# Will this change to a Trainium2 kernel pass its check?

The kernel runs 3 model parts in a row (electra, cnx2, lstm) on the 8 cores of one Trainium2 chip. It is written with Tile and Bass and kept as a source tree under src/, which a build step joins into one file. The check builds it, runs it in the instruction-level simulator with the race detector on, and compares the outputs with a reference. The source before the change passes.

## The change

~~~diff
--- a/src/cnx2/loads.py
+++ b/src/cnx2/loads.py
@@ -5,8 +5,8 @@
 from src.cnx2.config import D, HALF, KT, MT, TAPS
 class Block:
     pass
-def load(env, b):
-    w, I, add = Block(), lambda n: env.ins[f"cnx2_{n}{b}"], env.stream.add
+def load(env, b, w):
+    I, add = lambda n: env.ins[f"cnx2_{n}{b}"], env.stream.add
     w.up, w.down, w.up_tiles = [], [], []
     def up(k):
         t = env.tile(f"c_wup{b}{k}", [128, 2, HALF], BF16)
@@ -22,12 +22,11 @@
         add(partial(up, k))
     for k in range(0, MT, 4):
         add(partial(down, k))
-    return w
-def vectors(env, b, w):
+def vectors(env, b, w, queue):
     I = lambda n: env.ins[f"cnx2_{n}{b}"]
     parts = [("taps", I("taps").rearrange("j d -> (j d)"))] + [(n, I(n)) for n in ("grn", "g_a", "b_a", "b_down", "ls", "b_up")]
     w.rows = Rows(env, f"c_rows{b}", parts)
-    env.stream.load(w.rows.loads(), queue=env.nc.gpsimd)
+    env.stream.load(w.rows.loads(), queue=queue)
 def columns(env, b, w):
     w.rows.columns(env.tile(f"c_cols{b}", [128, 128], F32), plan.VECS)
     w.bl = env.tile(f"c_bl{b}", [128, KT], F32)
--- a/src/electra/loads.py
+++ b/src/electra/loads.py
@@ -1,5 +1,4 @@
 from functools import partial
-from concourse import bass
 from src.common.consts import BF16, F32
 from src.common.vecs import Rows
 from src.electra import plan
@@ -36,10 +35,6 @@
         w.wup.append(t[:])
         w.up_tiles.append(t)
         load([(t, t[:], I("w_up")[128 * k:128 * k + 128, :])])
-    pid = pool.partition_id()
-    w.xr = env.tile("e_xr", [OWN, D], BF16)
-    load([(w.xr, w.xr[0:LOW, :], I("x")[bass.ds(pid * LOW, LOW), :]), (w.xr, w.xr[LOW:OWN, :], I("x")[bass.ds(pid * HIGH + SPLIT, HIGH), :])], queue=pool)
-    env.c.per_core(env.stream, pool, pid)
     down = I("w_down").rearrange("(k p) n -> p k n", p=128)
     def down_tiles(k):
         t = env.tile(f"e_wdn{k}", [128, 4, D], BF16)
@@ -47,6 +42,17 @@
         return [(t, t[:], down[:, k:k + 4, :])]
     for k in range(0, HT, 4):
         add(partial(down_tiles, k))
+def own_rows(env, w):
+    w.xr = env.tile("e_xr", [OWN, D], BF16)
+    def routes(r):
+        pieces, at = [(w.xr[0:LOW, :], w.x[r // 4][LOW * (r % 4):LOW * (r % 4) + LOW, :])], LOW
+        row, end = SPLIT + HIGH * r, SPLIT + HIGH * (r + 1)
+        while row < end:
+            n = min(end, row // 128 * 128 + 128) - row
+            pieces.append((w.xr[at:at + n, :], w.x[row // 128][row % 128:row % 128 + n, :]))
+            row, at = row + n, at + n
+        return [(r, pieces)]
+    env.ex.send(routes, lambda r: [w.xr[:]])
 def vectors(env, w):
     nc = env.nc
     w.rows.columns(env.tile("e_cols", [128, 128], F32), plan.VECS)
--- a/src/lstm/loads.py
+++ b/src/lstm/loads.py
@@ -12,30 +12,30 @@
     cols = [bass.ds(pid * OWN + D * g, OWN) for g in range(GATES)]
     w_in = I("w_in").rearrange("(k p) n -> p k n", p=128)
     back = I("w_back").rearrange("(r n) c -> r n c", r=8)
-    head, tail = back[:, 0:A, :].rearrange("r p n -> p r n"), back[:, A:OWN, :].rearrange("r (k p) n -> k r p n", p=16)
+    head, tail = back[:, 0:A, :].rearrange("r p n -> p r n"), back[:, A:OWN, :]
     def first():
         w.h0, w.c0 = env.tile("l_start", [SEQ, D], BF16), env.tile("l_c0", [SEQ, OWN], BF16)
         return [(w.h0, w.h0[:], I("h0")[:, :]), (w.c0, w.c0[:], I("c0")[:, bass.ds(pid * OWN, OWN)])]
+    def vectors():
+        w.rows = Rows(env, "l_rows", [("b_in", I("b_in")[0:6 * 128])] + [(n, I(n)) for n in ("b_o", "b_mup", "b_mdown", "g_m", "b_m")])
+        t, bias = w.rows.t, I("b_in").rearrange("(g n) -> g n", g=GATES)
+        return [(t, t[0:4, :], bias[:, bass.ds(pid * OWN, A)]),
+                (t, t[4:6, :].rearrange("q (h c) -> q h c", h=2), bias.rearrange("(q h) n -> q h n", h=2)[:, :, bass.ds(pid * OWN + A, B)]),
+                *w.rows.loads(skip=("b_in",))]
     def tiles(n, out, k):
         t = env.tile(f"l_w{n}{k}", [128, 4, GATES, OWN], BF16)
         out += [t[:, i, :, :] for i in range(4)]
         w.tiles[n].append(t)
         if n == "b" and k >= KA:
-            return [(t, t[:, i, g, :], tail[i][:, :, c]) for i in range(4) for g, c in enumerate(cols)]
+            return [(t, t[:, :, g, :], tail[:, :, c]) for g, c in enumerate(cols)]
         return [(t, t[:, :, g, :], (w_in if n == "i" else head)[:, k:k + 4, c]) for g, c in enumerate(cols)]
+    env.c.per_core(env.stream, env.nc.sync, pid)
     add(first)
+    add(vectors)
     for n, out in (("i", w.wi), ("b", w.wb)):
         for k in range(0, KT, 4):
             add(partial(tiles, n, out, k))
     return w
-def vectors(env, w):
-    I, pool = lambda n: env.ins["lstm_" + n], env.nc.gpsimd
-    pid = pool.partition_id()
-    w.rows = Rows(env, "l_rows", [("b_in", I("b_in")[0:6 * 128])] + [(n, I(n)) for n in ("b_o", "b_mup", "b_mdown", "g_m", "b_m")])
-    t, bias = w.rows.t, I("b_in").rearrange("(g n) -> g n", g=GATES)
-    env.stream.load([(t, t[0:4, :], bias[:, bass.ds(pid * OWN, A)]),
-                     (t, t[4:6, :].rearrange("q (h c) -> q h c", h=2), bias.rearrange("(q h) n -> q h n", h=2)[:, :, bass.ds(pid * OWN + A, B)]),
-                     *w.rows.loads(skip=("b_in",))], queue=pool)
 def post(env, w):
     I, add = lambda n: env.ins["lstm_" + n], env.stream.add
     w.up, w.down = [], []
@@ -44,8 +44,7 @@
         if not tail:
             w.o = env.tile("l_wo", [128, KA, OWN], BF16), env.tile("l_wot", [128, KT - KA, OWN], BF16)
             return [(w.o[0], w.o[0][:], w_o[:, 0:A, :].rearrange("r p c -> p r c"))]
-        rest = w_o[:, A:OWN, :].rearrange("r (k p) c -> k r p c", p=16)
-        return [(w.o[1], w.o[1][:, k, :], rest[k]) for k in range(KT - KA)]
+        return [(w.o[1], w.o[1][:], w_o[:, A:OWN, :])]
     def up_tiles(k):
         t = env.tile(f"l_wup{k}", [128, 4, HOWN], BF16)
         w.up += [t[:, i, :] for i in range(4)]
--- a/src/lstm/recur.py
+++ b/src/lstm/recur.py
@@ -38,16 +38,19 @@
     def warm(self, n):
         self.env.fill.warm(n, plan.WARM)
 BEHIND = {4: [(0, "project")], 6: [(0, "norm")], 7: [(0, "up", 0), (0, "up", 1)], 8: [(0, "up", 2), (0, "down", 0)],
-          9: [(0, "down", 1), (0, "down", 2)], 10: [(1, "project")], 11: [(0, "fold")]}
-TAIL = [(2, "project"), (1, "norm"), (0, "warm", 6), (2, "norm"), (2, "up", 0), (2, "up", 1), (2, "up", 2), (2, "down", 0), (2, "down", 1), (2, "down", 2),
-        (1, "up", 0), (1, "up", 1), (1, "up", 2), (1, "down", 0), (1, "down", 1), (1, "down", 2), (0, "store"), (2, "fold"), (1, "fold"), (2, "store"), (1, "store")]
+          9: [(0, "down", 1), (0, "down", 2)], 10: [(1, "project")], 11: [(1, "norm")]}
+TAIL = [(2, "project"), (1, "up", 0), (1, "up", 1), (1, "up", 2), (1, "down", 0), (1, "down", 1), (1, "down", 2), (2, "norm"), (2, "up", 0), (2, "up", 1),
+        (2, "up", 2), (2, "down", 0), (2, "down", 1), (2, "down", 2), (0, "fold"), (1, "fold"), (0, "store"), (2, "fold"), (1, "store"), (2, "store")]
+TURNS = {0: (32, 128), 2: (128, 192), 4: (192, 256), 6: (256, 320), 8: (320, 384)}
 WARM = 3
 def first(env, w, s0):
     now = gates.Gates(env, 0)
     now.bias(w)
     now.state(w, 0, s0[:])
     return now
-def run(env, w, now, xk, cell, buf):
+def run(env, w, now, x, cell, buf):
+    xk = x.t
+    x.turn(0, SEQ)
     batches, steps = [Behind(env, w, xk, buf, b) for b in range(len(BATCHES))], Steps(env, cell)
     for i in range(STEPS):
         if i == 0:
@@ -58,6 +61,8 @@
         env.stream.go(1, begun=(steps.begun, steps.n))
         prev = buf.trail[:, :, SEQ * i:SEQ * i + SEQ]
         share(env, h, prev)
+        if i in TURNS:
+            x.turn(*TURNS[i])
         if i == 0:
             now.drive(w, xk, step=1)
         if i % 2 == 0 and i + 2 < STEPS:
--- a/src/lstm/share.py
+++ b/src/lstm/share.py
@@ -1,6 +1,6 @@
 from src.lstm.config import KA, KT
 from src.lstm.step import UP
 def share(env, h, dst):
-    env.ex.gather([(dst[:, KA:KT, :], h[UP, 1, :], "R (k p) f -> S (R p) k f", {"k": KT - KA}),
+    env.ex.gather([(dst[:, KA:KT, :], h[UP, 1, :], "R (p k) f -> S (R p) k f", {"k": KT - KA}),
                    (dst[:, 0:KA, :], h[:, 0, :], "R p f -> S p R f", {})], [dst])
 
--- a/src/lstm/start.py
+++ b/src/lstm/start.py
@@ -7,7 +7,7 @@
     hp, s0, cell = env.tile("l_startp", [SEQ, KT * 128], BF16), env.tile("l_s0", [128, KT, SEQ], BF16), env.tile("l_cell", [128, 2, SEQ], F32)
     h = w.h0[:].rearrange("s (r n) -> s r n", r=8)
     nc.gpsimd.tensor_copy(out=hp[:, 0:KA * A].rearrange("s (r p) -> s r p", p=A), in_=h[:, :, 0:A])
-    nc.gpsimd.tensor_copy(out=hp[:, KA * A:].rearrange("s (k r p) -> s k r p", r=8, p=16), in_=h[:, :, A:OWN].rearrange("s r (k p) -> s k r p", p=16))
+    nc.gpsimd.tensor_copy(out=hp[:, KA * A:].rearrange("s (k r p) -> s k r p", r=8, p=16), in_=h[:, :, A:OWN].rearrange("s r (p k) -> s k r p", p=16))
     tp = env.bank(plan.START, [128, KT, SEQ], BF16, "l_h0tp")
     transposes(nc, tp, hp[:], SEQ, KT, eye)
     nc.vector.tensor_copy(out=s0[:], in_=tp[:])
@@ -17,9 +17,9 @@
     nc.vector.tensor_copy(out=cell[:, 0, :], in_=tp[:, 0, :])
     nc.vector.tensor_copy(out=cell[B:128, 1, :], in_=tp[B:128, 1, :])
     return s0, cell
-def by_feature(env, xT):
-    xk, nc = env.tile("l_xk", [128, XT, TOKENS], BF16), env.nc
-    for lo, hi, copy in ((0, 32, nc.vector.tensor_copy), (32, 96, nc.vector.tensor_copy), (96, 192, nc.vector.tensor_copy), (192, 384, nc.gpsimd.tensor_copy)):
-        copy(out=xk[:, :, lo:hi].rearrange("p k t -> p t k"), in_=xT[:, lo:hi, :])
-    return xk
+class ByFeature:
+    def __init__(self, env, xT):
+        self.nc, self.xT, self.t = env.nc, xT, env.tile("l_xk", [128, XT, TOKENS], BF16)
+    def turn(self, lo, hi):
+        self.nc.vector.tensor_copy(out=self.t[:, :, lo:hi].rearrange("p k t -> p t k"), in_=self.xT[:, lo:hi, :])
 
--- a/src/schedule.py
+++ b/src/schedule.py
@@ -13,11 +13,14 @@
 EXP, SQRT, SIGMOID = (getattr(mybir.ActivationFunctionType, n) for n in ("Exp", "Sqrt", "Sigmoid"))
 def electra(env, w, wc, sh):
     env.fill.warm(14, e_plan.WARM)
-    mixed = mix.mix(env, w, *attend.queries(env, w))
+    queries = attend.queries(env, w)
+    e_loads.own_rows(env, w)
+    mixed = mix.mix(env, w, *queries)
     mix.to_tokens(env, mixed, sh.mixK)
+    wl = l_loads.gates(env)
     env.preload(SQRT)
     e_loads.vectors(env, w)
-    c_loads.vectors(env, 1, wc[1])
+    c_loads.vectors(env, 1, wc[1], env.nc.gpsimd)
     c_loads.columns(env, 0, wc[0])
     c_loads.diagonals(env, 0, wc[0])
     env.fill("dve", 20)
@@ -27,6 +30,7 @@
     window.fill(env, yT, sh.win)
     e_hand.collect(env, e_hand.rows(env, w, v, rn), sh.lo, sh.hi)
     env.fill.warm(14, e_plan.WARM)
+    return wl
 def block(env, b, blocks, win, x, sh):
     w = blocks[b]
     h = conv.norm(env, b, w, conv.conv(env, b, w, win))
@@ -50,15 +54,15 @@
     env.fill.warm(16, c_plan.WARM)
     win = window.next_window(env, x, sh.po[0], sh.pr[0])
     window.keep(env, x, sh.pr[0])
-    l_loads.vectors(env, wl)
+    env.c.selectors()
     x = block(env, 1, w, win, x, sh)
     window.add_own(env, x, sh.po[1])
     down.merge(env, sh.po[1], sh.pr[1], halo=False)
     s0, cell = start.start(env, wl)
     env.preload(SIGMOID)
     x2 = window.output(env, x, sh.pr[1])
-    env.stream.go()
     l_loads.post(env, wl)
+    env.stream.go(2)
     c_hand.publish(env, x2, sh.xT)
     l_loads.split(env, wl)
     return x2, s0, cell
@@ -70,16 +74,15 @@
         env.fill = Fill(env)
         env.c = Consts(nc, arena)
         env.preload(EXP)
-        we = e_loads.first(env)
+        we, wc = e_loads.first(env), [c_loads.Block() for _ in range(2)]
+        c_loads.vectors(env, 0, wc[0], nc.scalar)
         sh = Shared(env)
         with exchange.opened(tc, sh.all(), 12) as env.ex:
             e_loads.second(env, we)
-            wc = [c_loads.load(env, b) for b in range(2)]
-            c_loads.vectors(env, 0, wc[0])
+            for b in range(2):
+                c_loads.load(env, b, wc[b])
             env.stream.go(5)
-            electra(env, we, wc, sh)
-            wl = l_loads.gates(env)
-            env.c.selectors()
+            wl = electra(env, we, wc, sh)
             x2, s0, cell = cnx2(env, wc, wl, sh)
             c_hand.collect(env, c_hand.rows(env, x2), sh.y1c)
             now = recur.first(env, wl, s0)
@@ -89,5 +92,5 @@
             c_hand.store(env, sh.y1c)
         buf = recur.Buffers(env)
         with exchange.opened(tc, buf.all(), 24) as env.ex:
-            recur.run(env, wl, now, start.by_feature(env, sh.xT), cell, buf)
+            recur.run(env, wl, now, start.ByFeature(env, sh.xT), cell, buf)
 
~~~

## Review

The diff moves loads, per-core constants, the e_xr fetch and the by-feature copies. Starting from src/schedule.py: in what order do tiles, stream calls and exchanges occur before the change, and what surrounds each hunk?

~~~text
$ cat -n src/schedule.py | sed -n '1,80p'
1	from concourse import mybir
2	from src.cnx2 import conv, down, grn, hand as c_hand, loads as c_loads, up, window
3	from src.common import exchange
4	from src.common.arena import Arena
5	from src.common.consts import Consts, SLOTS
6	from src.common.env import Env
7	from src.common.fill import Fill
8	from src.common.stream import Stream
9	from src.electra import attend, ffn, hand as e_hand, loads as e_loads, mix, plan as e_plan, proj
10	from src.cnx2 import plan as c_plan
11	from src.lstm import loads as l_loads, plan as l_plan, recur, start
12	from src.shared import Shared
13	EXP, SQRT, SIGMOID = (getattr(mybir.ActivationFunctionType, n) for n in ("Exp", "Sqrt", "Sigmoid"))
14	def electra(env, w, wc, sh):
15	    env.fill.warm(14, e_plan.WARM)
16	    mixed = mix.mix(env, w, *attend.queries(env, w))
17	    mix.to_tokens(env, mixed, sh.mixK)
18	    env.preload(SQRT)
19	    e_loads.vectors(env, w)
20	    c_loads.vectors(env, 1, wc[1])
21	    c_loads.columns(env, 0, wc[0])
22	    c_loads.diagonals(env, 0, wc[0])
23	    env.fill("dve", 20)
24	    env.fill.warm(14, e_plan.WARM)
25	    x1T, x1 = proj.attention_output(env, w, sh.mixK)
26	    yT, v, rn = e_hand.finish(env, w, ffn.up(env, w, x1T), x1)
27	    window.fill(env, yT, sh.win)
28	    e_hand.collect(env, e_hand.rows(env, w, v, rn), sh.lo, sh.hi)
29	    env.fill.warm(14, e_plan.WARM)
30	def block(env, b, blocks, win, x, sh):
31	    w = blocks[b]
32	    h = conv.norm(env, b, w, conv.conv(env, b, w, win))
33	    x = window.residual(env, b, w, x if b else window.turned(x), halo=b == 0)
34	    hid, ss = up.up(env, b, w, h)
35	    grn.share(env, ss, sh.ss[b])
36	    if b == 0:
37	        c_loads.columns(env, 1, blocks[1])
38	        c_loads.diagonals(env, 1, blocks[1])
39	    env.fill("dve", 12)
40	    env.fill.warm(20, c_plan.WARM)
41	    grn.scale(env, hid, grn.factor(env, b, w, sh.ss[b]))
42	    env.fill("dve", 14)
43	    down.down(env, b, w, hid, sh.po[b])
44	    return x
45	def cnx2(env, w, wl, sh):
46	    x = block(env, 0, w, window.by_feature(env, sh.win), sh.win, sh)
47	    window.add_own(env, x, sh.po[0])
48	    down.merge(env, sh.po[0], sh.pr[0], halo=True)
49	    env.fill("dve")
50	    env.fill.warm(16, c_plan.WARM)
51	    win = window.next_window(env, x, sh.po[0], sh.pr[0])
52	    window.keep(env, x, sh.pr[0])
53	    l_loads.vectors(env, wl)
54	    x = block(env, 1, w, win, x, sh)
55	    window.add_own(env, x, sh.po[1])
56	    down.merge(env, sh.po[1], sh.pr[1], halo=False)
57	    s0, cell = start.start(env, wl)
58	    env.preload(SIGMOID)
59	    x2 = window.output(env, x, sh.pr[1])
60	    env.stream.go()
61	    l_loads.post(env, wl)
62	    c_hand.publish(env, x2, sh.xT)
63	    l_loads.split(env, wl)
64	    return x2, s0, cell
65	def run(tc, ins, outs):
66	    nc = tc.nc
67	    with tc.sbuf_pool(name="arena", bufs=1) as sbuf, tc.psum_pool(name="banks", bufs=1) as psum, tc.manual_schedule():
68	        arena = Arena(sbuf, psum, [*SLOTS, *e_plan.SLOTS, *c_plan.SLOTS, *l_plan.SLOTS])
69	        env = Env(tc, nc, ins, outs, arena, Stream(tc))
70	        env.fill = Fill(env)
71	        env.c = Consts(nc, arena)
72	        env.preload(EXP)
73	        we = e_loads.first(env)
74	        sh = Shared(env)
75	        with exchange.opened(tc, sh.all(), 12) as env.ex:
76	            e_loads.second(env, we)
77	            wc = [c_loads.load(env, b) for b in range(2)]
78	            c_loads.vectors(env, 0, wc[0])
79	            env.stream.go(5)
80	            electra(env, we, wc, sh)
~~~

src/schedule.py showed one Arena of SLOTS from consts and three plans, Consts, Stream and exchange.opened with 12. From its imports: how does src/common/arena.py place a named tile, what happens when two names share bytes, and is there an order check?

~~~text
$ cat -n src/common/arena.py | sed -n '1,60p'
1	from dataclasses import dataclass
2	STAGES = ("load", "attend", "mix", "proj", "ffn", "hand", "conv0", "up0", "down0", "conv1", "up1", "down1", "pass", "recur", "tail", "end")
3	ALIGN, LIMIT = 64, 208 * 1024
4	BANK = 2048
5	@dataclass(frozen=True)
6	class Slot:
7	    name: str
8	    nbytes: int
9	    first: str
10	    last: str
11	    @property
12	    def life(self):
13	        return STAGES.index(self.first), STAGES.index(self.last)
14	def place(slots):
15	    placed, where = [], {}
16	    for s in slots:
17	        assert s.name not in where, f"two slots {s.name}"
18	        a, b = s.life
19	        size = -(-s.nbytes // ALIGN) * ALIGN
20	        busy = sorted((o, o + n) for o, n, (x, y) in placed if x <= b and a <= y)
21	        at = 0
22	        for lo, hi in busy:
23	            if at + size <= lo:
24	                break
25	            at = max(at, hi)
26	        assert at + size <= LIMIT, f"{s.name}: no room for {size} bytes from {s.first} to {s.last}"
27	        placed.append((at, size, (a, b)))
28	        where[s.name] = at
29	    return where
30	class Arena:
31	    def __init__(self, sbuf, psum, slots):
32	        self.sbuf, self.psum = sbuf, psum
33	        self.slots = {s.name: s for s in slots}
34	        self.where = place(slots)
35	        self.n_banks = 0
36	    def tile(self, name, shape, dtype):
37	        n = nbytes(shape, dtype)
38	        assert n <= self.slots[name].nbytes, f"{name}: {n} bytes in a slot of {self.slots[name].nbytes}"
39	        return self.sbuf.tile(list(shape), dtype, name=name, tag=name, offset=self.where[name])
40	    def bank(self, bank, shape, dtype, name):
41	        assert nbytes(shape, dtype) + bank * BANK <= 8 * BANK, name
42	        self.n_banks += 1
43	        return self.psum.tile(list(shape), dtype, name=name, tag=f"{name}_{self.n_banks}", offset=bank * BANK)
44	def nbytes(shape, dtype):
45	    n = 2 if "16" in str(dtype) else 4
46	    for d in shape[1:]:
47	        n *= d
48	    return n
~~~

src/common/arena.py lines 20-26 reuse bytes by declared stage lives, so a tile touched outside its life may share memory. Following that name Slot: what lives and sizes do all tiles have, including e_xr, c_rows0, l_start, l_rows, l_wi, l_wb and l_xk?

~~~text
$ grep -rnE 'Slot\(|SLOTS|\("[a-z_0-9]+", .*"(load|attend|mix|proj|ffn|hand|conv0|up0|down0|conv1|up1|down1|pass|recur|tail|end)"' src
src/electra/plan.py:3:SLOTS = [
src/electra/plan.py:4:    *(Slot(f"e_in{a}", 1024, "load", "attend") for a in range(TT)),
src/electra/plan.py:5:    Slot("e_wqk", 1024, "load", "attend"), Slot("e_wv", 512, "load", "attend"), Slot("e_first", 256, "load", "attend"),
src/electra/plan.py:6:    Slot("e_xT", 5120, "load", "attend"),
src/electra/plan.py:7:    Slot("e_rows", 256, "load", "ffn"), Slot("e_cols", 512, "load", "hand"),
src/electra/plan.py:8:    Slot("e_mixK", 640, "load", "proj"),
src/electra/plan.py:9:    Slot("e_y0lo", 2048, "load", "recur"), Slot("e_y0hi", 4096, "load", "recur"),
src/electra/plan.py:10:    Slot("e_xr", 1024, "load", "proj"), Slot("e_wo", 4096, "load", "proj"),
src/electra/plan.py:11:    *(Slot(f"e_wup{k}", 4096, "load", "ffn") for k in range(4)), *(Slot(f"e_wdn{k}", 4096, "load", "ffn") for k in range(0, 16, 4)),
src/electra/plan.py:12:    *(Slot(f"e_s{n}", 1024, "load", "hand") for n in ("g_a", "b_a", "g_m", "b_m")),
src/electra/plan.py:13:    Slot("e_qT", 1280, "attend", "mix"), Slot("e_kT", 1280, "attend", "mix"), Slot("e_val", 640, "attend", "mix"),
src/electra/plan.py:14:    *(Slot(f"e_p{a}", 1280, "attend", "mix") for a in range(TT)),
src/electra/plan.py:15:    Slot("e_pT", 6400, "attend", "mix"), Slot("e_sm", 64, "attend", "mix"),
src/electra/plan.py:16:    Slot("e_mix", 1280, "mix", "proj"),
src/electra/plan.py:17:    Slot("e_v1", 2048, "proj", "ffn"), Slot("e_z1", 1024, "proj", "ffn"), Slot("e_x1T", 640, "proj", "ffn"),
src/electra/plan.py:18:    Slot("e_x1", 2048, "proj", "ffn"), Slot("e_n1", 64, "proj", "ffn"),
src/electra/plan.py:19:    Slot("e_hid", 2560, "ffn", "ffn"),
src/electra/plan.py:20:    Slot("e_v2", 2048, "hand", "conv0"), Slot("e_z2", 1024, "hand", "conv0"), Slot("e_yT", 640, "hand", "conv0"),
src/electra/plan.py:21:    Slot("e_zf", 2048, "hand", "conv0"), Slot("e_y0", 1024, "hand", "up0"), Slot("e_n2", 64, "hand", "conv0"),
src/cnx2/plan.py:2:SLOTS = [Slot("c_win0", 832, "load", "down0"), Slot("c_xT", 4608, "load", "pass"), Slot("c_y1c", 6144, "load", "recur")]
src/cnx2/plan.py:4:    SLOTS += [
src/cnx2/plan.py:5:        Slot(f"c_ssall{_b}", 384, "load", f"down{_b}"),
src/cnx2/plan.py:6:        Slot(f"c_po{_b}", 1248, "load", f"down{_b}"), Slot(f"c_pr{_b}", 1248, "load", f"down{_b}"),
src/cnx2/plan.py:7:        *(Slot(f"c_wup{_b}{k}", 6144, "load", f"up{_b}") for k in range(0, 6, 2)), *(Slot(f"c_wdn{_b}{k}", 6144, "load", f"down{_b}") for k in range(0, 12, 4)),
src/cnx2/plan.py:8:        Slot(f"c_rows{_b}", 256, "load", f"up{_b}"),
src/cnx2/plan.py:9:        Slot(f"c_cols{_b}", 512, "load", f"down{_b}"), Slot(f"c_bl{_b}", 32, "load", f"down{_b}"),
src/cnx2/plan.py:10:        Slot(f"c_diag{_b}", 10752, "load", f"conv{_b}"),
src/cnx2/plan.py:11:        Slot(f"c_n{_b}", 128, f"conv{_b}", f"conv{_b}"), Slot(f"c_z{_b}", 1536, f"conv{_b}", f"conv{_b}"),
src/cnx2/plan.py:12:        Slot(f"c_h{_b}", 1152, f"conv{_b}", f"up{_b}"), Slot(f"c_hid{_b}", 2304, f"up{_b}", f"down{_b}"),
src/cnx2/plan.py:13:        Slot(f"c_sq{_b}", 2304, f"up{_b}", f"up{_b}"), Slot(f"c_ss{_b}", 64, f"up{_b}", f"down{_b}"),
src/cnx2/plan.py:14:        Slot(f"c_g{_b}", 384, f"up{_b}", f"down{_b}"),
src/cnx2/plan.py:15:        Slot(f"c_x{_b}", 2496, f"conv{_b}", "down1"),
src/cnx2/plan.py:17:SLOTS += [Slot("c_wink", 832, "hand", "conv0"), Slot("c_win1", 1248, "down0", "conv1"), Slot("c_x2", 1152, "down1", "recur"), Slot("c_y1", 1536, "pass", "recur")]
src/schedule.py:5:from src.common.consts import Consts, SLOTS
src/schedule.py:68:        arena = Arena(sbuf, psum, [*SLOTS, *e_plan.SLOTS, *c_plan.SLOTS, *l_plan.SLOTS])
src/common/arena.py:2:STAGES = ("load", "attend", "mix", "proj", "ffn", "hand", "conv0", "up0", "down0", "conv1", "up1", "down1", "pass", "recur", "tail", "end")
src/common/consts.py:9:SLOTS = [Slot("ones", 1024, "load", "end"), Slot("eye", 256, "load", "end"), Slot("ones_f", 512, "load", "end"),
src/common/consts.py:10:         Slot("core", 160, "load", "end"), Slot("small", 64, "load", "end"), Slot("rows01", 64, "load", "end")]
src/lstm/gates.py:4:SLOTS = ((0, 1), (2, 3, 4), (5,))
src/lstm/gates.py:14:            for i, c in enumerate(SLOTS[b]):
(58 lines in all)
~~~

The list showed e_xr load to proj, c_rows0 load to up0, and c_xT of 4608 bytes load to pass in src/cnx2/plan.py line 2, though the new turn reads sh.xT up to step 8. The 40 lines ended before the l_ slots. Which l_ slots are declared, with which lives?

~~~text
$ grep -rnE . src/lstm/plan.py
1:from src.common.arena import Slot
2:from src.lstm.config import BATCHES
3:SLOTS = [
4:    *(Slot(f"l_w{n}{k}", 6144, "conv0", "recur") for n in "ib" for k in (0, 4, 8)), Slot("l_wiB", 6144, "up1", "recur"), Slot("l_wbB", 6144, "up1", "recur"),
5:    Slot("l_rows", 256, "conv0", "tail"), Slot("l_cols", 512, "conv0", "tail"),
6:    Slot("l_start", 3072, "conv0", "pass"), Slot("l_startp", 3072, "conv0", "pass"), Slot("l_c0", 384, "conv0", "pass"),
7:    Slot("l_s0", 768, "conv0", "recur"), Slot("l_cell", 256, "conv0", "recur"),
8:    Slot("l_wo", 3072, "pass", "tail"), Slot("l_wot", 1536, "pass", "tail"), *(Slot(f"l_wup{k}", 3072, "pass", "tail") for k in (0, 4, 8)), *(Slot(f"l_wdn{k}", 3072, "pass", "tail") for k in range(3)),
9:    Slot("l_wg", 9216, "up1", "tail"), Slot("l_bg", 64, "up1", "tail"),
10:    Slot("l_selv", 4608, "pass", "pass"), Slot("l_sel", 2304, "pass", "tail"),
11:    Slot("l_xk", 4608, "pass", "tail"), Slot("l_trail", 9216, "pass", "tail"),
12:    *(Slot(f"l_a{i}", 768, "recur", "recur") for i in range(2)), *(Slot(f"l_t{i}", 1024, "recur", "recur") for i in range(2)),
13:    *(Slot(f"l_h{i}", 128, "recur", "recur") for i in range(2)),
14:]
15:for _b in range(len(BATCHES)):
16:    SLOTS += [Slot(f"l_x{_b}", 3072, "pass", "tail"), Slot(f"l_xst{_b}", 192, "pass", "tail"), Slot(f"l_got{_b}", 3072, "pass", "tail"),
17:              Slot(f"l_out{_b}", 3072, "pass", "tail")]
18:for _b in range(2):
19:    SLOTS += [Slot(f"l_xo{_b}", 384, "recur", "tail"), Slot(f"l_xos{_b}", 64, "recur", "tail"), Slot(f"l_n{_b}", 64, "recur", "tail"),
20:              Slot(f"l_z{_b}", 3072, "recur", "tail"), Slot(f"l_zT{_b}", 3072, "recur", "tail"), Slot(f"l_hid{_b}", 768, "recur", "tail"),
21:              Slot(f"l_part{_b}", 3072, "recur", "tail"), Slot(f"l_y{_b}", 3072, "recur", "tail")]
22:GATE_BANKS = ((0, 1, 2), (3, 4, 5))
23:POST = ((6, 7), (6, 7), (2, 3))
24:LAST, WARM = (1, 4, 5), 0
25:START, VECS = 6, 7
~~~

src/lstm/plan.py lines 12-13 start l_a, l_t and l_h in recur and lines 18-21 start l_xo, l_z, l_zT, l_part and l_y there, after the declared life of c_xT. src/common/consts.py holds the first slots and per_core. What precedes the placement, and what do per_core and selectors write and need?

~~~text
$ cat -n src/common/consts.py | sed -n '1,60p'
1	import numpy as np
2	from concourse import bass, mybir
3	from src.common.arena import Slot
4	BF16, F32 = mybir.dt.bfloat16, mybir.dt.float32
5	N_CORES = 8
6	ALU = mybir.AluOpType
7	HALF0, HALF1, SEL_OFF, RANK, LEFT, RIGHT = range(6)
8	ROWS01, CORE_COLS = 8, 40
9	SLOTS = [Slot("ones", 1024, "load", "end"), Slot("eye", 256, "load", "end"), Slot("ones_f", 512, "load", "end"),
10	         Slot("core", 160, "load", "end"), Slot("small", 64, "load", "end"), Slot("rows01", 64, "load", "end")]
11	def core_table():
12	    t = np.zeros((N_CORES, 128, CORE_COLS), np.float32)
13	    p, j = np.arange(128)[:, None], np.arange(16)[None, :]
14	    for r in range(N_CORES):
15	        t[r, :, HALF0] = 1.0 - r % 2
16	        t[r, :, HALF1] = r % 2
17	        t[r, :, SEL_OFF] = 192.0 * (r % 4)
18	        t[r, :, RANK] = r
19	        t[r, :, LEFT] = float(r >= 2)
20	        t[r, :, RIGHT] = float(r < 6)
21	        t[r, :, ROWS01:ROWS01 + 16] = p == 16 * r + j
22	        t[r, :, ROWS01 + 16:ROWS01 + 32] = p % 16 == j
23	    return t
24	class Consts:
25	    def __init__(self, nc, arena):
26	        self.nc, self.arena = nc, arena
27	        ones = arena.tile("ones", [128, 512], BF16)
28	        nc.vector.memset(ones[:], 1.0)
29	        self.ones = ones
30	        self.eye = arena.tile("eye", [128, 128], BF16)
31	        nc.gpsimd.affine_select(out=self.eye[:], in_=ones[:, 0:128], pattern=[[-1, 128]], compare_op=ALU.is_equal,
32	                                fill=0.0, base=0, channel_multiplier=1)
33	        self.small = arena.tile("small", [128, 8], F32)
34	        for at, value in ((0, -0.5), (1, 1e-5), (2, 1e-6)):
35	            nc.vector.memset(self.small[:, at:at + 1], value)
36	        self.ones_f = arena.tile("ones_f", [128, 128], F32)
37	        nc.vector.memset(self.ones_f[:], 1.0)
38	    def per_core(self, stream, queue, pid):
39	        self.core = self.arena.tile("core", [128, CORE_COLS], F32)
40	        table = self.nc.inline_tensor(core_table(), name="core_table")
41	        stream.load([(self.core, self.core[:], table[bass.ds(pid, 1), :, :].rearrange("o p c -> (o p) c"))], queue=queue)
42	        self.rows01 = self.arena.tile("rows01", [128, 32], BF16)
43	    def selectors(self):
44	        self.nc.gpsimd.tensor_copy(out=self.rows01[:], in_=self.core[:, ROWS01:CORE_COLS])
45	    def rows_of(self, T):
46	        assert T == 128
47	        return self.rows01[:, 0:16], self.rows01[:, 16:32]
48	    def scalar(self, col, rows=128):
49	        return self.core[0:rows, col:col + 1]
50	    def minus_half(self, rows):
51	        return self.small[0:rows, 0:1]
52	    def eps(self, value, rows):
53	        return self.small[0:rows, {1e-5: 1, 1e-6: 2}[value]:][:, 0:1]
~~~

In src/common/consts.py the selectors need core, loaded by per_core. First fit through the plans likely puts l_zT0 on 79744-82816 and c_xT on 80576-85184, so turn and l_zT0 may share bytes. Following the plan names l_z and l_x, in which file and line is each l_ tile allocated, and what is TT?

~~~text
$ grep -rnE 'tile\(f?"l_|TT =|TT,|xT\b.*(tile|Tile)|^(SEQ|TOKENS|XT|STEPS|BATCHES|KA|KT|A|B|OWN|D|GATES|BATCH)\b.*=' src
src/electra/mix.py:12:        self.pT, self.sm = env.tile("e_pT", [128, TT, TOKENS], BF16), env.tile("e_sm", [128, 16], F32)
src/electra/mix.py:29:        tp = self.env.bank(plan.TURN[a % 2], [128, TT, 128], BF16, f"e_ptp{a}")
src/electra/mix.py:30:        transposes(nc, tp, self.p[a][:], 128, TT, self.env.c.eye)
src/electra/config.py:1:TOKENS, D, HEADS, E, HID = 640, 512, 8, 64, 2048
src/electra/config.py:2:KT, HT, TT = D // 128, HID // 128, TOKENS // 128
src/electra/config.py:4:OWN = LOW + HIGH
src/electra/attend.py:14:    xT = env.tile("e_xT", [128, KT, TOKENS], BF16)
src/electra/attend.py:33:    val, vp = env.tile("e_val", [128, TT, E], BF16), env.bank(plan.V, [128, TT, E], F32, "e_vp")
src/cnx2/config.py:1:TOKENS, D, HID, TAPS, BLOCKS = 384, 768, 3072, 7, 2
src/cnx2/config.py:2:KT = D // 128
src/lstm/recur.py:12:        self.trail = env.tile("l_trail", [128, KT, TOKENS], BF16)
src/lstm/recur.py:13:        self.x, self.got, self.out = ([env.tile(f"l_{t}{b}", [T, D], BF16) for b in n] for t in ("x", "got", "out"))
src/lstm/recur.py:14:        self.stats = [env.tile(f"l_xst{b}", [T, 8, 6], F32) for b in n]
src/lstm/step.py:14:        a, t, h = env.tile(f"l_a{b}", [128, 6, SEQ], F32), env.tile(f"l_t{b}", [128, 8, SEQ], F32), env.tile(f"l_h{b}", [128, 2, SEQ], BF16)
src/lstm/config.py:1:STEPS, SEQ, D, HID = 12, 32, 1536, 3072
src/lstm/config.py:2:TOKENS, X = STEPS * SEQ, 768
src/lstm/config.py:3:KT, XT = D // 128, X // 128
src/lstm/config.py:4:OWN, HOWN = D // 8, HID // 8
src/lstm/config.py:9:GATES = 4
src/lstm/config.py:10:A, B = 128, 64
src/lstm/config.py:11:KA = 8
src/lstm/config.py:12:BATCHES = ((0, 4), (4, 8), (8, 12))
src/lstm/start.py:7:    hp, s0, cell = env.tile("l_startp", [SEQ, KT * 128], BF16), env.tile("l_s0", [128, KT, SEQ], BF16), env.tile("l_cell", [128, 2, SEQ], F32)
src/lstm/start.py:21:    xk, nc = env.tile("l_xk", [128, XT, TOKENS], BF16), env.nc
src/lstm/mlp.py:8:    rn = RowNorm(nc, env.c, env.tile(f"l_n{b % 2}", [128, 16], F32), T, EPS)
src/lstm/mlp.py:10:    z, zT = env.tile(f"l_z{b % 2}", [128, D], BF16), env.tile(f"l_zT{b % 2}", [128, KT, T], BF16)
src/lstm/mlp.py:22:        self.hid, self.part = env.tile(f"l_hid{b % 2}", [128, HT, T], BF16), env.tile(f"l_part{b % 2}", [128, D], BF16)
src/lstm/fold.py:10:    out = env.tile(f"l_y{b % 2}", [N, D], BF16)
src/lstm/loads.py:17:        w.h0, w.c0 = env.tile("l_start", [SEQ, D], BF16), env.tile("l_c0", [SEQ, OWN], BF16)
src/lstm/loads.py:20:        t = env.tile(f"l_w{n}{k}", [128, 4, GATES, OWN], BF16)
src/lstm/loads.py:45:            w.o = env.tile("l_wo", [128, KA, OWN], BF16), env.tile("l_wot", [128, KT - KA, OWN], BF16)
src/lstm/loads.py:50:        t = env.tile(f"l_wup{k}", [128, 4, HOWN], BF16)
src/lstm/loads.py:54:        t = env.tile(f"l_wdn{k}", [128, D], BF16)
src/lstm/loads.py:64:    w.wiB, w.wbB = (env.tile(f"l_w{n}B", [128, KT, GATES * B], BF16) for n in "ib")
src/lstm/loads.py:69:    v, w.sel = env.tile("l_selv", [128, XT, OWN], F32), env.tile("l_sel", [128, XT, OWN], BF16)
src/lstm/loads.py:74:    w.rows.columns(env.tile("l_cols", [128, 128], F32), plan.VECS)
src/lstm/loads.py:75:    w.wg, w.bg = env.tile("l_wg", [128, KT, HOWN], BF16), env.tile("l_bg", [128, 16], F32)
src/lstm/out.py:14:    xo, st = env.tile(f"l_xo{b % 2}", [128, OWN], BF16), env.tile(f"l_xos{b % 2}", [128, 6], F32)
~~~

The diff for src/lstm/recur.py adds turns at steps 0, 2, 4, 6 and 8 beside BEHIND work. The same placement question carries on here: in which order within a step do the turns, the background batches and stream.go stand?

~~~text
$ cat -n src/lstm/recur.py | sed -n '1,80p'
1	from functools import partial
2	from concourse import mybir
3	from src.common.consts import BF16, F32
4	from src.lstm import fold, gates, loads, mlp, out, plan
5	from src.lstm.share import share
6	from src.lstm.step import BANKS, Steps
7	from src.lstm.config import BATCHES, D, KT, SEQ, STEPS, T, TOKENS
8	SQRT = mybir.ActivationFunctionType.Sqrt
9	class Buffers:
10	    def __init__(self, env):
11	        n = range(len(BATCHES))
12	        self.trail = env.tile("l_trail", [128, KT, TOKENS], BF16)
13	        self.x, self.got, self.out = ([env.tile(f"l_{t}{b}", [T, D], BF16) for b in n] for t in ("x", "got", "out"))
14	        self.stats = [env.tile(f"l_xst{b}", [T, 8, 6], F32) for b in n]
15	        for t in self.out:
16	            env.nc.gpsimd.memset(t[:], 0.0)
17	    def all(self):
18	        return [t[:] for t in (self.trail, *self.x, *self.stats, *self.got, *self.out)]
19	class Behind:
20	    def __init__(self, env, w, xk, buf, b):
21	        self.env, self.w, self.xk, self.buf, self.b = env, w, xk, buf, b
22	    def project(self):
23	        out.project(self.env, self.w, self.b, self.xk, self.buf.trail, self.buf.x[self.b], self.buf.stats[self.b])
24	    def norm(self):
25	        zT = mlp.norm(self.env, self.b, self.buf.x[self.b], self.buf.stats[self.b], last=self.b == len(BATCHES) - 1)
26	        self.mlp = mlp.Mlp(self.env, self.w, self.b, zT)
27	    def up(self, m):
28	        self.mlp.up(m)
29	    def down(self, n):
30	        self.mlp.down(n)
31	        if n == 2:
32	            self.mlp.send(self.buf.got[self.b])
33	    def fold(self):
34	        y2 = fold.fold(self.env, self.w, self.b, self.buf.x[self.b], self.buf.got[self.b])
35	        fold.collect(self.env, self.b, y2, self.buf.out[self.b])
36	    def store(self):
37	        fold.store(self.env, self.b, self.buf.out[self.b])
38	    def warm(self, n):
39	        self.env.fill.warm(n, plan.WARM)
40	BEHIND = {4: [(0, "project")], 6: [(0, "norm")], 7: [(0, "up", 0), (0, "up", 1)], 8: [(0, "up", 2), (0, "down", 0)],
41	          9: [(0, "down", 1), (0, "down", 2)], 10: [(1, "project")], 11: [(0, "fold")]}
42	TAIL = [(2, "project"), (1, "norm"), (0, "warm", 6), (2, "norm"), (2, "up", 0), (2, "up", 1), (2, "up", 2), (2, "down", 0), (2, "down", 1), (2, "down", 2),
43	        (1, "up", 0), (1, "up", 1), (1, "up", 2), (1, "down", 0), (1, "down", 1), (1, "down", 2), (0, "store"), (2, "fold"), (1, "fold"), (2, "store"), (1, "store")]
44	WARM = 3
45	def first(env, w, s0):
46	    now = gates.Gates(env, 0)
47	    now.bias(w)
48	    now.state(w, 0, s0[:])
49	    return now
50	def run(env, w, now, xk, cell, buf):
51	    batches, steps = [Behind(env, w, xk, buf, b) for b in range(len(BATCHES))], Steps(env, cell)
52	    for i in range(STEPS):
53	        if i == 0:
54	            products, reads = [partial(now.drive, w, xk, (b,), step=0) for b in range(BANKS)], [*w.tiles["i"], w.wiB, xk]
55	        else:
56	            products, reads = [partial(now.state, w, i, prev, (b,)) for b in range(BANKS)], [*w.tiles["b"], w.wbB, buf.trail]
57	        h = steps.run(now.tiles, i, products, reads)
58	        env.stream.go(1, begun=(steps.begun, steps.n))
59	        prev = buf.trail[:, :, SEQ * i:SEQ * i + SEQ]
60	        share(env, h, prev)
61	        if i == 0:
62	            now.drive(w, xk, step=1)
63	        if i % 2 == 0 and i + 2 < STEPS:
64	            then = gates.Gates(env, i // 2 + 1)
65	            then.bias(w)
66	            then.drive(w, xk, (2, 0))
67	        elif i % 2 and i + 1 < STEPS:
68	            then.drive(w, xk, (1,))
69	        if i == 5:
70	            loads.fold_norm(env, w)
71	        for b, stage, *args in BEHIND.get(i, ()):
72	            getattr(batches[b], stage)(*args)
73	        if i + 1 < STEPS:
74	            if i not in BEHIND:
75	                then.warm(WARM)
76	            if i % 2:
77	                now = then
78	    env.preload(SQRT)
79	    for b, stage, *args in TAIL:
80	        getattr(batches[b], stage)(*args)
~~~

BEHIND in src/lstm/recur.py puts batch 0 norm at step 6, ahead of the new turn of step 8, and src/lstm/mlp.py line 10 allocates l_z0. By first fit l_zT0 likely covers 80576-82816 of c_xT. Which engines write l_z0, and what do they wait for?

~~~text
$ cat -n src/lstm/mlp.py | sed -n '1,30p'
1	from src.common.consts import ALU, BF16, F32
2	from src.common.mm import chain
3	from src.common.norms import RowNorm, transposes
4	from src.lstm import plan
5	from src.lstm.config import D, EPS, HT, KT, T
6	def norm(env, b, x, stats, last):
7	    nc = env.nc
8	    rn = RowNorm(nc, env.c, env.tile(f"l_n{b % 2}", [128, 16], F32), T, EPS)
9	    rn.aggregate(stats[:], by_act=last)
10	    z, zT = env.tile(f"l_z{b % 2}", [128, D], BF16), env.tile(f"l_zT{b % 2}", [128, KT, T], BF16)
11	    for i in range(3):
12	        rn.by_dve(z[:, 512 * i:512 * i + 512], x[:, 512 * i:512 * i + 512])
13	    for g in range(2):
14	        tp = env.bank(plan.POST[b][g], [128, 6, T], BF16, f"l_ztp{b}{g}")
15	        transposes(nc, tp, z[:, 768 * g:768 * g + 768], T, 6, env.c.eye)
16	        for i in (0, 3):
17	            (nc.scalar.copy if g else nc.vector.tensor_copy)(out=zT[:, 6 * g + i:6 * g + i + 3, :], in_=tp[:, i:i + 3, :])
18	    return zT
19	class Mlp:
20	    def __init__(self, env, w, b, zT):
21	        self.env, self.w, self.b, self.zT = env, w, b, zT
22	        self.hid, self.part = env.tile(f"l_hid{b % 2}", [128, HT, T], BF16), env.tile(f"l_part{b % 2}", [128, D], BF16)
23	        banks = plan.LAST if b == 2 else plan.POST[b][:1]
24	        self.h = [env.bank(bank, [128, HT // len(banks), T], F32, f"l_h{b}{bank}") for bank in banks]
25	    def tile(self, m):
26	        return self.h[m][:, 0, :] if len(self.h) > 1 else self.h[0][:, m, :]
27	    def up(self, m):
28	        nc, w = self.env.nc, self.w
29	        chain(nc, self.tile(m), [(w.wg[:, k, 128 * m:128 * m + 128], self.zT[:, k, :]) for k in range(KT)])
30	        for i in (m,) if self.b == 2 else range(HT) if m == HT - 1 else ():
~~~

The order is now known: norm at step 6 allocates l_z0 and turn at step 8 reads sh.xT. What remains of this question is the library rule. Where in lib/concourse does Tile handle a tile placed at an offset over an older one, its release and its overlap?

~~~text
$ grep -rnE 'offset.*(overlap|overlaps)|overlap.*(tile|slot|release|offset)|released|deadlock|manual_schedule|use.after' lib/concourse
(library or docs, not printed)
~~~

src/lstm/mlp.py line 12 writes l_z0 by by_dve at step 6, before the step 8 turn on vector; turns 6 and 8 read tokens from 256, byte 3072 of c_xT, beyond the 2240 bytes likely overlapped. The lib grep pointed to tile_rust.pyi and slot waits without the rule. Do the docs say when an overlapped offset is released?

~~~text
$ grep -rnE 'offset=|overlap|same bytes|last (use|access|read)|slot wait|manual_schedule' docs
(library or docs, not printed)
~~~

The docs search pointed to docs/trainium-docs/programming-models/02-tile.md, line 48 and lines 60-65, on tiles placed at an offset, but the rule was cut off. For l_zT0 over c_xT: does the first write wait for whole older tiles or just shared bytes, and what becomes of a later read of the older tile?

~~~text
$ cat -n docs/trainium-docs/programming-models/02-tile.md | sed -n '44,74p'
(library or docs, not printed)
~~~

02-tile.md line 48 says that with offset= a tile is first written only after the last use of each tile written earlier on its bytes, and line 62 lists a "Deadlock detected!" at the compile when a single instruction has one of two tiles with shared bytes as its input and the other as its output. To close the l_zT0 question: is sh.xT the tile c_xT with 12 bytes per token, and which lines read it?

~~~text
$ grep -rnE 'c_xT|\.xT\b|c_win0|def by_dve|vector\.(tensor_scalar|scalar_tensor)' src
src/electra/attend.py:24:    nc.vector.tensor_scalar(out=qT[:, 0:FIRST], in0=banks[0][0:E, :], scalar1=SCALE, scalar2=None, op0=ALU.mult)
src/cnx2/down.py:18:                nc.vector.tensor_scalar(out=po[:, MID, m], in0=y[:, i, :], scalar1=ls[:, m:m + 1], scalar2=None, op0=ALU.mult)
src/cnx2/grn.py:18:    nc.vector.tensor_scalar(out=f, in0=root[:, 0:MT], scalar1=c.scalar(HALF0), scalar2=None, op0=ALU.mult)
src/cnx2/grn.py:19:    nc.vector.scalar_tensor_tensor(out=f, in0=root[:, MT:], scalar=c.scalar(HALF1), in1=f, op0=ALU.mult, op1=ALU.add)
src/cnx2/grn.py:21:    nc.vector.tensor_scalar(out=den, in0=tot[:], scalar1=1.0 / HID, scalar2=GRN_EPS, op0=ALU.mult, op1=ALU.add)
src/cnx2/grn.py:23:    nc.vector.tensor_scalar(out=f, in0=f, scalar1=den, scalar2=1.0, op0=ALU.mult, op1=ALU.add)
src/cnx2/grn.py:31:            nc.vector.tensor_scalar(out=hid[:, m, :], in0=hid[:, m, :], scalar1=f[:, m:m + 1], scalar2=None, op0=ALU.mult)
src/cnx2/plan.py:2:SLOTS = [Slot("c_win0", 832, "load", "down0"), Slot("c_xT", 4608, "load", "pass"), Slot("c_y1c", 6144, "load", "recur")]
src/cnx2/loads.py:38:        env.nc.vector.tensor_scalar(out=w.diag[:, k, j, :], in0=env.c.eye[:], scalar1=w.rows.col("taps", i=j * KT + k), scalar2=None, op0=ALU.mult)
src/schedule.py:62:    c_hand.publish(env, x2, sh.xT)
src/schedule.py:92:            recur.run(env, wl, now, start.by_feature(env, sh.xT), cell, buf)
src/common/softmax.py:11:    nc.vector.tensor_scalar(out=out, in0=out, scalar1=inv, scalar2=None, op0=ALU.mult)
src/common/norms.py:20:            nc.vector.tensor_scalar(out=self.col(2), in0=self.col(1), scalar1=self.eps, scalar2=None, op0=ALU.add)
src/common/norms.py:23:        self.nc.vector.scalar_tensor_tensor(out=self.col(3), in0=self.col(0), scalar=-1.0, in1=self.col(2), op0=ALU.mult, op1=ALU.mult)
src/common/norms.py:24:    def by_dve(self, out, v, eng=None):
src/common/norms.py:37:            nc.vector.tensor_scalar(out=out[:, k, :], in0=tp[:, k, :], scalar1=g, scalar2=b, op0=ALU.mult, op1=ALU.add)
src/shared.py:9:        self.win = t("c_win0", [128, WINDOW, KT], BF16)
src/shared.py:12:        self.xT, self.y1c = t("c_xT", [128, TOKENS, C_KT], BF16), t("c_y1c", [PAIR, 4, C_D], BF16)
src/shared.py:19:        return [t[:] for t in (self.mixK, self.lo, self.hi, self.win, *self.ss, *self.po, *self.pr, self.xT, self.y1c)]
src/lstm/mlp.py:31:            nc.vector.tensor_scalar(out=self.hid[:, i, :], in0=self.tile(i), scalar1=w.bg[:, i:i + 1], scalar2=0.0, op0=ALU.add, op1=ALU.max)
src/lstm/loads.py:71:    env.nc.vector.tensor_scalar(out=w.sel[:], in0=v[:], scalar1=env.c.scalar(SEL_OFF), scalar2=0.0, op0=ALU.add, op1=ALU.is_equal)
src/lstm/loads.py:84:        nc.vector.tensor_scalar(out=w.wg[:, k, :], in0=w.up[k], scalar1=w.rows.col("g_m", i=k), scalar2=None, op0=ALU.mult)
~~~

src/shared.py line 12 answers: sh.xT is c_xT, [128, TOKENS, C_KT] in BF16, and 4608 bytes over 384 tokens is 12 bytes per token. With the placement, the order of steps and the offset rule read, what does the check report for the changed kernel?

## Verdict

1. The change replaces by_feature, which issued every copy out of sh.xT before the first step, by ByFeature.turn on vector; the last pieces are issued in steps 6 and 8.
2. sh.xT is c_xT (src/shared.py:12), declared load to pass (src/cnx2/plan.py:2). First fit (src/common/arena.py:14-29) puts c_win0 at 79744-80576 and c_xT at 80576-85184. The slot l_z0, 3072 bytes, recur to tail (src/lstm/plan.py:20), fits the gap 76160-79488 (3328) and takes 76160-79232. The next slot, l_zT0, also 3072 bytes, takes 79744-82816, over 2240 bytes of c_xT.
3. BEHIND runs norm of batch 0 at step 6; mlp.py:10 allocates l_z0 and l_zT0; line 12 writes l_z0 by by_dve, and line 17 writes l_zT0, its first half on vector. The turn of step 8 comes after it.
4. Turns 6 and 8 read bytes from 12 x 256 = 3072, outside the shared 2240, so the data would survive. But 02-tile.md:48 makes the first write wait for the last use of the whole older tile. That use is turn 8, likely behind the waiting write on the vector engine in the manual order. Before the change the last use stood ahead of the write.
5. This weighs most and gives a cycle: deadlock.
6. Still open, not closed by lines read: stream.go counts after gates moved forward (l_wi and l_wb lie over e_wo, e_wup, e_wdn), readers of core before per_core, the e_xr routes through the exchange semaphores, the (p k) against (k p) row order of w_back and w_o, and the early scalar queue load of c_rows0.

Forecast: deadlock.

## The check

~~~text
tile_stack_electra_cnx2_lstm.py: 42 modules, 1473 lines
E   concourse.bass_interp.DeadlockException: Deadlock detected!
E   Tile l_zT0_4610 (needed by I-4621, InstTensorCopy from src/lstm/mlp.py:17) is waiting for a slot of tag 'l_zT0' (without tag= or offset=, a tile's tag is its name) of pool 'arena' (bufs=1); live tiles on the bytes of that tag's free slots: c_xT_179.
E   If tiles on the same bytes must be live at the same time, give one of them other bytes, for example with offset= or a larger ring window.
Core 0 deadlocked waiting for tile slot l_zT0_4610 (space=SB, bytes=393216, tag=Some("l_zT0_arena_95")) in I-4621
Core 0 deadlocked waiting for tile slot l_zT0_4610 (space=SB, bytes=393216, tag=Some("l_zT0_arena_95")) in I-4630
(cores stuck: [0]; every core's waits and its program are in check.log)
1 failed
~~~

## Finding the cause

The check named l_zT0 of src/lstm/mlp.py line 17 waiting on c_xT, the pair of the trace. Does a longer declared life of c_xT in src/cnx2/plan.py line 2 cure it within the arena limit?

The message names l_zT0, written at src/lstm/mlp.py:17, waiting for its bytes while c_xT is live on them. src/cnx2/plan.py:2 declares c_xT from load to pass, so place in src/common/arena.py:20 lets slots that start in recur, such as l_zT0 (src/lstm/plan.py:20), take its bytes. The change replaced by_feature, whose copies out of sh.xT all stood before the first step, by ByFeature.turn with TURNS in src/lstm/recur.py: the last read of c_xT is the turn of step 8 on vector, while BEHIND issues norm of batch 0, which writes l_zT0, at step 6. The first write of l_zT0 waits for the last use of c_xT, and that use stands later in the manual order, so neither can go.

~~~diff
--- a/src/cnx2/plan.py
+++ b/src/cnx2/plan.py
@@ -1,5 +1,5 @@
 from src.common.arena import Slot
-SLOTS = [Slot("c_win0", 832, "load", "down0"), Slot("c_xT", 4608, "load", "pass"), Slot("c_y1c", 6144, "load", "recur")]
+SLOTS = [Slot("c_win0", 832, "load", "down0"), Slot("c_xT", 4608, "load", "recur"), Slot("c_y1c", 6144, "load", "recur")]
 for _b in range(2):
     SLOTS += [
         Slot(f"c_ssall{_b}", 384, "load", f"down{_b}"),
~~~

The arena assertion likely holds, since the recur and tail slots have other free bytes, and l_zT0 moves off c_xT. The build likely finds no cycle on c_xT, and the kernel likely passes; a fault elsewhere in the change remains possible.

~~~text
tile_stack_electra_cnx2_lstm.py: 42 modules, 1473 lines
Relative error of output 0 in the simulator: 2.967e-03
Relative error of output 1 in the simulator: 4.986e-03
Relative error of output 2 in the simulator: 6.097e-03
1 passed
~~~

## Why

ByFeature.turn moved the last read of sh.xT, the tile c_xT, to step 8 of src/lstm/recur.py, while src/cnx2/plan.py still declared c_xT from load to pass, so first fit put l_zT0 on part of its bytes. Norm of batch 0, issued at step 6, first writes l_zT0 in src/lstm/mlp.py:17. For SBUF tiles placed with offset=, 02-tile.md delays that first write until every tile written earlier on those bytes is no longer used; here the last use was issued later. The build stopped with l_zT0 waiting on c_xT. With only the declared life of c_xT extended to recur, the changed kernel passed.

In these runs the build failed where a read of c_xT stood after the first write of a tile on its bytes, and the kernel passed where all its reads stood before that write or its declared life reached the stage of the last read.

Read before the verdict: src/schedule.py:1-80, src/common/arena.py:1-60, src/common/consts.py:1-60, src/lstm/recur.py:1-80, src/lstm/mlp.py:1-30, docs/trainium-docs/programming-models/02-tile.md:44-74.
